# Will this change to a Trainium2 kernel pass its check?

The kernel runs 3 model parts in a row (vitl, musicgen, llama1b) on the 8 cores of one Trainium2 chip. It is written with Tile and Bass and kept as a source tree under src/, which a build step joins into one file. The check builds it, runs it in the instruction-level simulator with the race detector on, and compares the outputs with a reference. The source before the change passes.

## The change

~~~diff
--- a/src/common/rownorm.py
+++ b/src/common/rownorm.py
@@ -52,7 +52,7 @@
     warm.spin(k, spins)
     nc.tensor.wait_ge(left, 1)
     for j in range(4):
-        one = nc.tensor.transpose(ps[:, j, :], k.hn[:, j * P : (j + 1) * P], k.ident[:])
+        one = nc.tensor.transpose(ps[:, j, :], k.hn[:, j::4], k.ident[:])
     one.then_inc(turn, 1)
     v.wait_ge(turn, 1)
     for c in range(2):
--- a/src/common/stream.py
+++ b/src/common/stream.py
@@ -2,6 +2,16 @@
 from src.common.dims import P
 from src.common.order import whole
 SLOTS = 8
+def k_rows(name, src):
+    if name.endswith(("_w_ck", "_w_cv")):
+        view = src.rearrange("(p a) n -> p a n", p=P)
+        return lambda kt, n: view[:, kt : kt + n, :]
+    if src.shape[0] == 1024 and name.endswith(("_w_q", "_w_k", "_w_v", "_w_cq", "_w_up")):
+        view = src.rearrange("(c p j) n -> p c (j n)", c=2, j=4)
+        cols = src.shape[1]
+        return lambda kt, n: view if n == 8 else view[:, kt // 4, kt % 4 * cols : (kt % 4 + n) * cols]
+    view = src.rearrange("(a p) n -> p a n", p=P)
+    return lambda kt, n: view[:, kt : kt + n, :]
 class Weight:
     def __init__(self, step, cols):
         self.step, self.cols, self.by_index = step, cols, {}
@@ -24,8 +34,8 @@
             for name, pieces, *some in plan:
                 src = self.k.ins[name]
                 kts, cols = src.shape[0] // P, src.shape[1]
-                view = src.rearrange("(a p) c -> p a c", p=P)
                 step = kts // pieces
+                rows = k_rows(name, src)
                 w = self.w.setdefault(name, Weight(step, cols))
                 for i in range(*some or (0, pieces)):
                     size = step * cols * 2
@@ -36,7 +46,9 @@
                     s = self.n % SLOTS
                     if count[s]:
                         nc.sync.wait_ge(self.sem[s], 16 * count[s])
-                    nc.sync.dma_start(out=t[:], in_=view[:, i * step : (i + 1) * step, :]).then_inc(self.sem[s], 16)
+                    source = rows(i * step, step)
+                    out = t[:] if tuple(source.shape) == tuple(t.shape) else t[:].rearrange("p (c j) n -> p c (j n)", c=step // 4) if step == 8 else t[:].rearrange("p j n -> p (j n)")
+                    nc.sync.dma_start(out=out, in_=source).then_inc(self.sem[s], 16)
                     count[s] += 1
                     done[(self.sem[s], 16 * count[s])] = whole(t)
                     self.n += 1
--- a/src/common/vectors.py
+++ b/src/common/vectors.py
@@ -1,35 +1,44 @@
-from src.common.dims import F32, P
+from src.common.dims import F32, HALF, P
 from src.common.order import whole
-FIRST = (("vitl_g_a", 8), ("vitl_b_a", 8), ("vitl_b_q", 1), ("vitl_b_k", 1), ("vitl_b_v", 1))
+FIRST = ("vitl_g_a", "vitl_b_a"), (("vitl_b_q", 1), ("vitl_b_k", 1), ("vitl_b_v", 1))
 REST = (
-    ("vitl_g_m", 8), ("vitl_b_m", 8), ("vitl_b_up", 4), ("musicgen_g_a", 8), ("musicgen_b_a", 8), ("musicgen_g_c", 8), ("musicgen_b_c", 8),
-    ("musicgen_g_m", 8), ("musicgen_b_m", 8), ("llama1b_g_m", 16),
+    ("vitl_g_m", "vitl_b_m", "musicgen_g_a", "musicgen_b_a", "musicgen_g_c", "musicgen_b_c", "musicgen_g_m", "musicgen_b_m"),
+    (("vitl_b_up", 4), ("llama1b_g_m", 16)),
 )
 def load(k, group, queue, came):
-    total, tag = sum(n for _, n in group), group[0][0]
-    assert total <= P
-    rows = k.arena.place("rows_" + tag, [total, P], offset=k.arena.wide + 4096 + 256 * len(k.cols))
-    cols = k.arena.place("cols_" + tag, [P, total], F32)
-    if group is REST:
-        k.cols16 = k.arena.place("cols16", [P, total])
+    norms, others = group
+    n, total, i = 2 * len(norms), sum(r for _, r in others), len(k.cols)
+    at = k.arena.wide + 4096 + 1536 * i
+    halves, rows = k.arena.place(f"halves{i}", [n, HALF], offset=at), k.arena.place(f"rows{i}", [total, P], offset=at + 1024)
+    cols = k.arena.place(f"cols{i}", [P, 4 * n + total], F32)
+    if i:
+        k.cols16 = k.arena.place("cols16", [P, 4 * n + total])
     k.cols.append(cols)
-    k.vec_rows[tag] = rows, cols, total
-    with k.tc.tile_critical(name="vectors", done={(came, 16 * len(group)): whole(rows)}):
+    k.vec_rows.append((halves, rows))
+    with k.tc.tile_critical(name="vectors", done={(came, 16 * (len(norms) + len(others))): whole(halves, rows)}):
+        for v, name in enumerate(norms):
+            queue.dma_start(out=halves[2 * v : 2 * v + 2, :], in_=k.ins[name].rearrange("(c f) -> c f", c=2)).then_inc(came, 16)
+            k.col[name] = (cols, 8 * v)
         at = 0
-        for name, n in group:
-            queue.dma_start(out=rows[at : at + n, :], in_=k.ins[name].rearrange("(r c) -> r c", r=n)).then_inc(came, 16)
-            k.col[name] = (cols, at)
-            at += n
-def turn(k, group, bank):
-    nc, (rows, cols, total), (turned, copied) = k.nc, k.vec_rows[group[0][0]], k.s_norm[:2]
-    rest = group is REST
-    done = {(turned, 1): whole(rows, k.ident), (copied, 2 if rest else 1): whole(cols, k.banks.t[bank], *([k.cols16] if rest else []))}
+        for name, r in others:
+            queue.dma_start(out=rows[at : at + r, :], in_=k.ins[name].rearrange("(r c) -> r c", r=r)).then_inc(came, 16)
+            k.col[name] = (cols, 4 * n + at)
+            at += r
+def turn(k, i, banks):
+    nc, (halves, rows), cols, (turned, copied) = k.nc, k.vec_rows[i], k.cols[i], k.s_norm[:2]
+    n, total = halves.shape[0], rows.shape[0]
+    ps = k.banks.h(banks[0])[:, : 4 * n].rearrange("p (j v) -> p j v", j=4)
+    other = k.banks.h(banks[1])[:, :total]
+    outs = [cols, k.cols16] if i else [cols]
+    done = {(turned, 1): whole(halves, rows, k.ident), (copied, 2 * len(outs)): whole(*outs, *(k.banks.t[b] for b in banks))}
     with k.tc.tile_critical(name="vectors_turn", done=done):
-        nc.tensor.transpose(k.banks.h(bank)[:, :total], rows[:], k.ident[:total, :total]).then_inc(turned, 1)
+        for j in range(4):
+            nc.tensor.transpose(ps[:, j, :], halves[:, j::4], k.ident[:n, :n])
+        nc.tensor.transpose(other, rows[:], k.ident[:total, :total]).then_inc(turned, 1)
         nc.vector.wait_ge(turned, 1)
-        nc.vector.tensor_copy(cols[:], k.banks.h(bank)[:, :total]).then_inc(copied, 1)
-        if rest:
-            nc.vector.tensor_copy(k.cols16[:], k.banks.h(bank)[:, :total]).then_inc(copied, 1)
+        for out in outs:
+            nc.vector.tensor_copy(out[:, : 4 * n].rearrange("p (v j) -> p j v", j=4), ps).then_inc(copied, 1)
+            nc.vector.tensor_copy(out[:, 4 * n :], other).then_inc(copied, 1)
 def vec(k, name, i=0, n=1, cols=None):
     own, at = k.col[name]
     return (own if cols is None else cols)[:, at + i : at + i + n]
--- a/src/musicgen/source.py
+++ b/src/musicgen/source.py
@@ -12,7 +12,7 @@
     done |= {(mm, 1): whole(k.memT, *w[L + "w_ck"].pieces, *w[L + "w_cv"].pieces), (out, 2): whole(k.ckvOwn, k.banks.t[6])}
     with k.tc.tile_critical(name="source", done=done):
         for kt in range(MT):
-            one = nc.tensor.transpose(ps[:, kt, :], k.mem[:, kt * P : (kt + 1) * P], k.ident[:])
+            one = nc.tensor.transpose(ps[:, kt, :], k.mem[:, kt::MT], k.ident[:])
         one.then_inc(turned, 1)
         nc.vector.wait_ge(turned, 1)
         nc.vector.tensor_copy(k.memT[:], ps).then_inc(copied, 1)
--- a/src/schedule.py
+++ b/src/schedule.py
@@ -12,7 +12,7 @@
 from src.vitl import finish, inputs, norm_in
 from src.vitl import plan as vitl_plan
 def place(k):
-    k.col, k.cols, k.vec_rows = {}, [], {}
+    k.col, k.cols, k.vec_rows = {}, [], []
     vitl_plan.place(k)
     rownorm.place(k)
     heads.place(k)
@@ -39,18 +39,19 @@
     load(weights.FIRST)
     vectors.load(k, vectors.FIRST, k.nc.scalar, k.stream.sem[7])
     consts.build(k)
+    load(weights.START[:1])
     vectors.load(k, vectors.REST, k.nc.sync, k.s_kept)
     inputs.rows(k)
-    load(weights.START)
+    load(weights.START[1:])
     load(weights.VITL_OUT, (k.go, 2))
     load(weights.VITL_FEED_FORWARD, (k.go, 3))
     load(weights.VITL_FINISH, (k.go, 4))
     norm_in.run(k)
-    vectors.turn(k, vectors.FIRST, 0)
+    vectors.turn(k, 0, (0, 1))
     norm_in.gains(k)
 def vitl_layer(k):
     vitl.attention(k)
-    vectors.turn(k, vectors.REST, 4)
+    vectors.turn(k, 1, (4, 5))
     source.run(k)
     vitl.feed_forward_gains(k)
     vitl.output(k)
--- a/src/vitl/norm_in.py
+++ b/src/vitl/norm_in.py
@@ -26,7 +26,8 @@
                 nc.vector.tensor_scalar(xs[t - 1][:], xs[t - 1][:], k.vst2[:, t - 1, 0:1], k.vroot[:, t - 1 : t], ALU.subtract, ALU.mult).then_inc(norm, 1)
                 nc.tensor.wait_ge(norm, t)
                 for kt in range(KT):
-                    mm = nc.tensor.transpose(spot(k, kt)[:, (t - 1) * P : t * P], xs[t - 1][:, kt * P : (kt + 1) * P], k.ident[:])
+                    columns = xs[t - 1][:, HALF * (kt // 4) + kt % 4 : HALF * (kt // 4 + 1) : 4]
+                    mm = nc.tensor.transpose(spot(k, kt)[:, (t - 1) * P : t * P], columns, k.ident[:])
                     if t == TILES and kt % 2:
                         mm.then_inc(turn, 1)
                     if t == 1 and kt == 0:
--- a/src/vitl/plan.py
+++ b/src/vitl/plan.py
@@ -4,7 +4,7 @@
     k.xs = [ar.place(f"xs{t}", [P, D], offset=ar.big + 2 * D * t) for t in range(3)]
     k.hT = [ar.place(f"hT{kt}", [P, TOK], offset=ar.big + 6144 + 768 * kt) for kt in range(KT)]
     k.vst6, k.vst2, k.vroot = ar.place("vst6", [P, 3, 2, 6], F32), ar.place("vst2", [P, 3, 2], F32), ar.place("vroot", [P, 3], F32)
-    k.own = ar.place("own", [P, HALF], offset=ar.wide + 5120)
+    k.own = ar.place("own", [P, HALF], offset=ar.wide + 7168)
     k.bias_rows = ar.place("bias_rows", [33, D])
     k.hAll = ar.place("hAll", [P, 8, KT, OWN])
     k.mixR = ar.place("mixR", [P, 8 * OWN + PAD - OWN])
~~~

## Review

The diff moves k.own in src/vitl/plan.py from ar.wide + 5120 to ar.wide + 7168 and places halves and rows in src/common/vectors.py from ar.wide + 4096. Which tiles in src/ are placed at offsets under wide or big, and which of them overlap these bytes?

~~~text
$ grep -rnE 'arena\.wide|ar\.wide|\bwide\b|offset=' src
src/vitl/plan.py:4:    k.xs = [ar.place(f"xs{t}", [P, D], offset=ar.big + 2 * D * t) for t in range(3)]
src/vitl/plan.py:5:    k.hT = [ar.place(f"hT{kt}", [P, TOK], offset=ar.big + 6144 + 768 * kt) for kt in range(KT)]
src/vitl/plan.py:7:    k.own = ar.place("own", [P, HALF], offset=ar.wide + 5120)
src/musicgen/plan.py:5:    at = ar.wide
src/musicgen/plan.py:6:    k.mem, k.memT = ar.place("mem", [P, MT * P], offset=at), ar.place("memT", [P, MT, P], offset=at + 1536)
src/musicgen/plan.py:7:    k.ckvOwn = ar.place("ckvOwn", [P, 2, P], offset=at + 3072)
src/musicgen/plan.py:10:    k.cp, k.cpT = ar.place("cp", [P, 8, P], offset=at), ar.place("cpT", [P, 8, P], offset=at + 2048)
src/musicgen/plan.py:11:    k.cq = [ar.place(f"cq{g}", [P, KT // 2, PAD], offset=at + 4096 + 512 * g) for g in range(2)]
src/musicgen/plan.py:12:    k.cmix = ar.place("cmix", [P, KT, PAD], offset=at + 5120)
src/common/selfattn.py:8:    k.prob = [ar.place(f"prob{i}", [P, TOK], offset=at + 2304 + 768 * i) for i in range(3)]
src/common/selfattn.py:9:    k.probT = ar.place("probT", [P, 2, TILES, TOK], offset=at + 4608)
src/common/selfattn.py:10:    k.mixT = ar.place("mixT", [P, TOK], offset=at + 9216)
src/common/arena.py:9:        self.wide = self.mid + MID
src/common/arena.py:10:        self.ring = self.wide + WIDE
src/common/arena.py:12:    def place(self, name, shape, dtype=BF16, offset=None):
src/common/arena.py:20:        return self.nc.alloc_sbuf_tensor_at(name, shape, dtype, offset=offset)
src/common/rows_out.py:6:    k.rows_sent = k.arena.place("rows_sent", [P, HALF], offset=k.arena.wide + 6144)
src/common/stream.py:34:                    t = self.k.arena.place(f"{name}_{i}", [P, step, cols], offset=self.k.arena.ring + self.at)
src/common/mlp.py:9:    k.sig = [ar.place(f"sig{i}", [P, TOK], F32, offset=ar.mid + 1536 * i) for i in range(2)]
src/common/mlp.py:10:    k.hidT = ar.place("hidT", [P, HT, TOK], offset=ar.mid + 3072)
src/common/mlp.py:11:    k.part = [ar.place(f"part{g}", [P, 8, 4 * OWN], offset=ar.big + 3072 * g) for g in range(PIECES)]
src/common/mlp.py:12:    k.parts = [ar.place(f"parts{g}", [P, 8 * 4 * OWN + PAD - OWN], offset=ar.big + 6144 + 3136 * g) for g in range(PIECES)]
src/common/vectors.py:11:    rows = k.arena.place("rows_" + tag, [total, P], offset=k.arena.wide + 4096 + 256 * len(k.cols))
src/common/heads.py:7:    k.qT, k.kT = ar.place("qT", [P, TOK], offset=at), ar.place("kT", [P, TOK], offset=at + 768)
src/common/heads.py:8:    k.v = ar.place("v", [P, TILES, P], offset=at + 1536)
src/llama1b/plan.py:8:    k.uAll = ar.place("uAll", [P, 8, KT, MINE], offset=at)
src/llama1b/plan.py:9:    k.rawAll = ar.place("rawAll", [P, 8, 2 * MINE], offset=at + 3072)
src/llama1b/plan.py:10:    k.raw = ar.place("raw", [P, 2, ROWS], offset=at + 3840)
src/llama1b/plan.py:11:    k.silu = [ar.place(f"silu{i}", [P, 2, ROWS], F32, offset=at + 4224 + 768 * i) for i in range(2)]
src/llama1b/plan.py:12:    k.hid = [ar.place(f"hid{g}", [P, 4 * ROWS], offset=at + 5760 + 768 * g) for g in range(PIECES)]
src/llama1b/plan.py:13:    k.hidAll = [ar.place(f"hidAll{g}", [P, 8, 4 * ROWS], offset=ar.big + 6144 * g) for g in range(PIECES)]
src/llama1b/plan.py:14:    k.lown = ar.place("lown", [ROWS, OUT], offset=ar.wide)
~~~

The diff places tiles through k.arena.place with explicit offsets and others without. How does the arena in src/common lay out bytes, and what is the size of the region that begins at wide?

~~~text
$ cat -n src/common/arena.py | sed -n '1,60p'
1	from src.common.dims import BF16, F32, P
2	BIG, MID, WIDE, RING = 12544, 9984, 8192, 132 * 1024
3	LIMIT = 207 * 1024
4	class Arena:
5	    def __init__(self, nc, base):
6	        self.nc, self.base = nc, base
7	        self.big = base
8	        self.mid = self.big + BIG
9	        self.wide = self.mid + MID
10	        self.ring = self.wide + WIDE
11	        self.at = self.ring + RING
12	    def place(self, name, shape, dtype=BF16, offset=None):
13	        size = 2 if dtype == BF16 else 4
14	        for n in shape[1:]:
15	            size *= n
16	        if offset is None:
17	            offset = self.at
18	            self.at += (size + 63) // 64 * 64
19	        assert max(self.at, offset + size) <= LIMIT, (name, self.at)
20	        return self.nc.alloc_sbuf_tensor_at(name, shape, dtype, offset=offset)
21	class Banks:
22	    def __init__(self, nc):
23	        self.t = [nc.alloc_psum_tensor(f"bank{i}", [P, 512], F32) for i in range(8)]
24	    def f(self, i):
25	        return self.t[i][:]
26	    def h(self, i):
27	        return self.t[i][:].bitcast(BF16)
~~~

src/common/arena.py lines 2 to 11 set WIDE to 8192 bytes with ring next. By the diff halves1 begins at wide + 4096 + 1536 = 5632 and rows1 at 6656; src/common/rows_out.py line 6 puts rows_sent at wide + 6144. What does src/vitl/inputs.py load, on which queues, and where is k.own filled?

~~~text
$ cat -n src/vitl/inputs.py | sed -n '1,60p'
1	from concourse import bass
2	from src.common import rownorm
3	from src.common.dims import HALF, OWN, P, PAD
4	from src.common.order import whole
5	from src.vitl.config import L
6	def positions(k):
7	    came = k.stream.sem[4:7]
8	    with k.tc.tile_critical(name="vitl_x", done={(s, 16): whole(k.xs[t]) for t, s in enumerate(came)}):
9	        for t in range(3):
10	            k.nc.sync.dma_start(out=k.xs[t][:], in_=k.ins[L + "x"][t * P : (t + 1) * P, :]).then_inc(came[t], 16)
11	        k.nc.scalar.preload_act_table_set(rownorm.TABLE)
12	def rows(k):
13	    pool, sync, clear, came, mem = k.nc.gpsimd, k.nc.sync, k.s_pair[0], k.s_pool, k.s_rows
14	    pid = pool.partition_id()
15	    done = {(clear, 2): whole(k.mixR), (came, 32): whole(k.own), (mem, 48): whole(k.bias_rows, k.mem)}
16	    with k.tc.tile_critical(name="vitl_inputs", done=done):
17	        pool.memset(k.own[:], 0.0).then_inc(clear, 1)
18	        pool.memset(k.mixR[:, 8 * OWN :], 0.0).then_inc(clear, 1)
19	        pool.wait_ge(clear, 2)
20	        for c in range(2):
21	            own = k.ins[L + "x"][bass.ds(pid * OWN, OWN), HALF * c : HALF * (c + 1)]
22	            pool.dma_start(out=k.own[PAD * c : PAD * c + OWN, :], in_=own).then_inc(came, 16)
23	        sync.dma_start(out=k.mem[:], in_=k.ins["musicgen_mem"][:, :]).then_inc(mem, 16)
24	        for i, name in enumerate(("b_o", "b_down")):
25	            sync.dma_start(out=k.bias_rows[32 * i : 32 * i + 1, :], in_=k.ins[L + name].rearrange("(a f) -> a f", a=1)).then_inc(mem, 16)
~~~

The first listing showed k.own and rows_sent under wide, and the diff also uses s_kept, s_norm, the stream semaphores and k.go. Which lines of src/ read, write, signal or await k.own, rows_sent, s_kept, s_norm and the stream semaphores, and which lines use rows_out?

~~~text
$ grep -rnE 'k\.own\b|rows_sent|s_kept|s_norm|stream\.sem|vec_rows|cols16|rows_out|k\.cols\b' src
src/vitl/norm_in.py:40:    done[(even, 4)] += whole(k.cols[0])
src/vitl/norm_in.py:41:    done[(odd, 4)] += whole(k.cols[0])
src/vitl/inputs.py:7:    came = k.stream.sem[4:7]
src/vitl/inputs.py:15:    done = {(clear, 2): whole(k.mixR), (came, 32): whole(k.own), (mem, 48): whole(k.bias_rows, k.mem)}
src/vitl/inputs.py:17:        pool.memset(k.own[:], 0.0).then_inc(clear, 1)
src/vitl/inputs.py:22:            pool.dma_start(out=k.own[PAD * c : PAD * c + OWN, :], in_=own).then_inc(came, 16)
src/vitl/plan.py:7:    k.own = ar.place("own", [P, HALF], offset=ar.wide + 5120)
src/vitl/blocks.py:23:        heads.project(k, L, lambda kt: k.hT[kt][:], lhs, [*k.hT, k.cols[0]], (vec(k, L + "b_q"), vec(k, L + "b_k")))
src/vitl/blocks.py:24:        selfattn.attend(k, L, False, vec(k, L + "b_v"), k.cols[:1])
src/vitl/blocks.py:28:        outproj.run(k, L + "out", k.stream.w[L + "w_o"], mix_lhs(k), [k.mixR, k.own, k.bias_rows], [k.own], k.bias_rows[0:1, :], (5, 14), True, ACT.Sigmoid)
src/musicgen/blocks.py:1:from src.common import affine, exchange, heads, mlp, outproj, rows_out, selfattn
src/musicgen/blocks.py:7:    moved = k.s_kept
src/musicgen/blocks.py:24:    rows_out.send(k, 0)
src/schedule.py:2:from src.common import affine, consts, heads, mlp, outproj, rownorm, rows_out, selfattn, vectors
src/schedule.py:15:    k.col, k.cols, k.vec_rows = {}, [], {}
src/schedule.py:26:    rows_out.place(k)
src/schedule.py:40:    vectors.load(k, vectors.FIRST, k.nc.scalar, k.stream.sem[7])
src/schedule.py:42:    vectors.load(k, vectors.REST, k.nc.sync, k.s_kept)
src/schedule.py:62:    rows_out.keep(k)
src/schedule.py:83:    rows_out.keep(k)
src/schedule.py:87:    rows_out.send(k, 1)
src/schedule.py:88:    rows_out.store(k, 0)
src/schedule.py:89:    rows_out.store(k, 1)
src/common/rows_out.py:5:    (k.s_kept,) = k.sems("rows_out", "kept")
src/common/rows_out.py:6:    k.rows_sent = k.arena.place("rows_sent", [P, HALF], offset=k.arena.wide + 6144)
src/common/rows_out.py:9:    with k.tc.tile_critical(name="rows_out", done={(k.s_kept, 1): whole(k.rows_sent, k.hi)}):
src/common/rows_out.py:10:        k.nc.vector.tensor_copy(k.rows_sent[:], k.hi[:]).then_inc(k.s_kept, 1)
src/common/rows_out.py:14:        rank0.send(k, cc, slots, [k.rows_sent[PAD * c : PAD * c + OWN, :] for c in range(2)])
src/common/vectors.py:11:    rows = k.arena.place("rows_" + tag, [total, P], offset=k.arena.wide + 4096 + 256 * len(k.cols))
src/common/vectors.py:14:        k.cols16 = k.arena.place("cols16", [P, total])
src/common/vectors.py:15:    k.cols.append(cols)
src/common/vectors.py:16:    k.vec_rows[tag] = rows, cols, total
src/common/vectors.py:24:    nc, (rows, cols, total), (turned, copied) = k.nc, k.vec_rows[group[0][0]], k.s_norm[:2]
src/common/vectors.py:26:    done = {(turned, 1): whole(rows, k.ident), (copied, 2 if rest else 1): whole(cols, k.banks.t[bank], *([k.cols16] if rest else []))}
src/common/vectors.py:32:            nc.vector.tensor_copy(k.cols16[:], k.banks.h(bank)[:, :total]).then_inc(copied, 1)
src/common/affine.py:13:    done = {(mm, 1): whole(k.cols16), (scaled, KT * len(weights)): whole(*(p for w in weights for p in w.pieces)), (made, 1): whole(k.banks.t[BANK])}
src/common/affine.py:15:    done[last] = done.get(last, []) + whole(out, *([times[0]] if times else []), k.cols[1])
src/common/affine.py:19:                one = nc.tensor.matmul(ps[:, i : i + 1], w.at(kt)[:, m * P : (m + 1) * P], vec(k, bias, kt, 1, k.cols16), start=kt == 0, stop=kt == KT - 1)
src/common/rownorm.py:13:    k.s_norm = k.sems("norm", "st root left turn out raw")
src/common/rownorm.py:28:    nc, v, y, (st, root, left, turn, out, _) = k.nc, k.nc.vector, k.banks.f(Y), k.s_norm
(44 lines in all)
~~~

The diff reorders load and vectors.load in src/schedule.py and places turn 1 after vitl.attention. In what order do the layers and the loads run there?

~~~text
$ cat -n src/schedule.py | sed -n '1,80p'
1	from src import weights
2	from src.common import affine, consts, heads, mlp, outproj, rownorm, rows_out, selfattn, vectors
3	from src.common.stream import Stream
4	from src.llama1b import combine, down, gate_up
5	from src.llama1b import plan as llama_plan
6	from src.llama1b import rows as llama_rows
7	from src.musicgen import blocks as musicgen
8	from src.musicgen import cross
9	from src.musicgen import plan as musicgen_plan
10	from src.musicgen import source
11	from src.vitl import blocks as vitl
12	from src.vitl import finish, inputs, norm_in
13	from src.vitl import plan as vitl_plan
14	def place(k):
15	    k.col, k.cols, k.vec_rows = {}, [], {}
16	    vitl_plan.place(k)
17	    rownorm.place(k)
18	    heads.place(k)
19	    selfattn.place(k)
20	    outproj.place(k)
21	    affine.place(k)
22	    mlp.place(k)
23	    finish.place(k)
24	    musicgen_plan.place(k)
25	    llama_plan.place(k)
26	    rows_out.place(k)
27	    k.stream = Stream(k)
28	    k.go, k.s_pool = k.sems("stream", "go pool")
29	def run(k):
30	    place(k)
31	    with k.tc.manual_schedule():
32	        start(k)
33	        vitl_layer(k)
34	        musicgen_layer(k)
35	        llama_layer(k)
36	def start(k):
37	    load = k.stream.load
38	    inputs.positions(k)
39	    load(weights.FIRST)
40	    vectors.load(k, vectors.FIRST, k.nc.scalar, k.stream.sem[7])
41	    consts.build(k)
42	    vectors.load(k, vectors.REST, k.nc.sync, k.s_kept)
43	    inputs.rows(k)
44	    load(weights.START)
45	    load(weights.VITL_OUT, (k.go, 2))
46	    load(weights.VITL_FEED_FORWARD, (k.go, 3))
47	    load(weights.VITL_FINISH, (k.go, 4))
48	    norm_in.run(k)
49	    vectors.turn(k, vectors.FIRST, 0)
50	    norm_in.gains(k)
51	def vitl_layer(k):
52	    vitl.attention(k)
53	    vectors.turn(k, vectors.REST, 4)
54	    source.run(k)
55	    vitl.feed_forward_gains(k)
56	    vitl.output(k)
57	    vitl.feed_forward(k)
58	    musicgen.head_gains(k)
59	    with vitl.opened_h(k) as cc:
60	        finish.run(k)
61	        vitl.gather_h(k, cc)
62	    rows_out.keep(k)
63	    k.stream.load(weights.MUSICGEN_HEADS, (k.go, 5))
64	def musicgen_layer(k):
65	    musicgen.attention(k)
66	    musicgen.query_gains(k)
67	    k.stream.load(weights.MUSICGEN_OUT, (k.go, 6))
68	    musicgen.output(k)
69	    cross.queries(k)
70	    k.stream.load(weights.MUSICGEN_FEED_FORWARD, (k.go, 7))
71	    cross.attend(k)
72	    musicgen.cross_output(k)
73	    musicgen.feed_forward_gains(k)
74	    tiles = [(name, kt) for name in ("w_gate", "w_up") for kt in range(8)]
75	    combine.run(k, tiles[:11])
76	    musicgen.feed_forward(k)
77	    combine.run(k, tiles[11:])
78	    k.stream.load(weights.LLAMA_ROWS, (k.go, 8))
79	def llama_layer(k):
80	    with llama_rows.opened(k) as cc:
~~~

src/vitl/inputs.py lines 7 to 10 use stream semaphores 4 to 6 for xs, and pool fills k.own. src/schedule.py lines 37 to 50 show vectors on semaphore 7 before the START load, which the diff splits. How does src/common/stream.py count each semaphore and gate a load?

~~~text
$ cat -n src/common/stream.py | sed -n '1,60p'
1	from src.common.arena import RING
2	from src.common.dims import P
3	from src.common.order import whole
4	SLOTS = 8
5	class Weight:
6	    def __init__(self, step, cols):
7	        self.step, self.cols, self.by_index = step, cols, {}
8	    @property
9	    def pieces(self):
10	        return [self.by_index[i] for i in sorted(self.by_index)]
11	    def piece(self, kt):
12	        return self.by_index[kt // self.step]
13	    def at(self, kt):
14	        return self.piece(kt)[:, kt % self.step, :]
15	class Stream:
16	    def __init__(self, k):
17	        self.k, self.at, self.n, self.w = k, 0, 0, {}
18	        self.sem = k.sems("stream", " ".join(f"s{i}" for i in range(SLOTS)))
19	    def load(self, plan, hold=None):
20	        nc, done, count = self.k.nc, {}, [0] * SLOTS
21	        with self.k.tc.tile_critical(name="stream", done=done):
22	            if hold is not None:
23	                nc.sync.wait_ge(*hold)
24	            for name, pieces, *some in plan:
25	                src = self.k.ins[name]
26	                kts, cols = src.shape[0] // P, src.shape[1]
27	                view = src.rearrange("(a p) c -> p a c", p=P)
28	                step = kts // pieces
29	                w = self.w.setdefault(name, Weight(step, cols))
30	                for i in range(*some or (0, pieces)):
31	                    size = step * cols * 2
32	                    if self.at + size > RING:
33	                        self.at = 0
34	                    t = self.k.arena.place(f"{name}_{i}", [P, step, cols], offset=self.k.arena.ring + self.at)
35	                    self.at += size
36	                    s = self.n % SLOTS
37	                    if count[s]:
38	                        nc.sync.wait_ge(self.sem[s], 16 * count[s])
39	                    nc.sync.dma_start(out=t[:], in_=view[:, i * step : (i + 1) * step, :]).then_inc(self.sem[s], 16)
40	                    count[s] += 1
41	                    done[(self.sem[s], 16 * count[s])] = whole(t)
42	                    self.n += 1
43	                    w.by_index[i] = t
~~~

rows_sent is written on vector in src/common/rows_out.py line 10, in keep, after turn of REST. The split of START depends on its first entry. Which matrices stand in FIRST and START, with how many pieces, and which names does the new k_rows permute?

~~~text
$ cat -n src/weights.py | sed -n '1,60p'
1	from src.llama1b.config import L as LLAMA
2	from src.musicgen.config import L as MUSICGEN
3	from src.vitl.config import L as VITL
4	HEADS, OUT, FEED_FORWARD = (("w_q", 1), ("w_k", 1), ("w_v", 1)), ("w_o", 4), (("w_up", 2), ("w_down", 2))
5	def named(layer, *entries):
6	    return tuple((layer + name, *rest) for name, *rest in entries)
7	FIRST = named(VITL, *HEADS)
8	START = named(VITL, OUT) + named(MUSICGEN, ("w_ck", 1), ("w_cv", 1)) + named(VITL, *FEED_FORWARD) + named(MUSICGEN, *HEADS)
9	VITL_OUT = named(MUSICGEN, (*OUT, 0, 2))
10	VITL_FEED_FORWARD = named(MUSICGEN, (*OUT, 2, 4), ("w_cq", 4))
11	VITL_FINISH = named(MUSICGEN, ("w_co", 4, 0, 3))
12	MUSICGEN_HEADS = named(MUSICGEN, ("w_co", 4, 3, 4), *FEED_FORWARD) + named(LLAMA, ("w_gate", 8, 0, 2))
13	MUSICGEN_OUT = named(LLAMA, ("w_gate", 8, 2, 8), ("w_up", 8, 0, 7))
14	MUSICGEN_FEED_FORWARD = named(LLAMA, ("w_up", 8, 7, 8), ("w_down", 8, 0, 5))
15	LLAMA_ROWS = named(LLAMA, ("w_down", 8, 5, 8))
~~~

The diff changes the transposes in src/vitl/norm_in.py and adds bank 1 to the turn that follows it. Which banks does norm_in hold, who signals their release, and which gains read k.cols[0]?

~~~text
$ cat -n src/vitl/norm_in.py | sed -n '1,60p'
1	from src.common.dims import ACT, ALU, D, HALF, KT, P, TOK
2	from src.common import rownorm, warm
3	from src.common.order import whole
4	from src.common.vectors import vec
5	from src.vitl.config import L
6	TILES = TOK // P
7	def spot(k, kt):
8	    return k.banks.h(3 + kt // 2)[:, kt % 2 * TOK : (kt % 2 + 1) * TOK]
9	def run(k):
10	    nc, xs, (st, root, norm, turn) = k.nc, k.xs, k.s_mlp[:4]
11	    done = {(st, 9): whole(k.vst6), (root, 6): whole(k.vst2, k.eps), (norm, 3): whole(k.vroot)}
12	    done |= {(turn, n + 1): whole(k.banks.t[3 + n], *(xs if n == 3 else [])) for n in range(4)}
13	    done[(turn, 4)] += warm.spun(k)
14	    with k.tc.tile_critical(name="vitl_norm_in", done=done):
15	        warm.spin(k, 12)
16	        for t in range(TILES + 1):
17	            if t < TILES:
18	                for c in range(2):
19	                    nc.vector.bn_stats(k.vst6[:, t, c, :], xs[t][:, c * HALF : (c + 1) * HALF]).then_inc(st, 1)
20	                nc.vector.wait_ge(st, 3 * t + 2)
21	                nc.vector.bn_aggr(k.vst2[:, t, :], k.vst6[:, t]).then_inc(st, 1)
22	                nc.scalar.wait_ge(st, 3 * t + 3)
23	                rownorm.inverse_root(k, k.vroot[:, t : t + 1], k.vst2[:, t, 1:2], root, 2 * t)
24	            if t:
25	                nc.vector.wait_ge(root, 2 * t)
26	                nc.vector.tensor_scalar(xs[t - 1][:], xs[t - 1][:], k.vst2[:, t - 1, 0:1], k.vroot[:, t - 1 : t], ALU.subtract, ALU.mult).then_inc(norm, 1)
27	                nc.tensor.wait_ge(norm, t)
28	                for kt in range(KT):
29	                    mm = nc.tensor.transpose(spot(k, kt)[:, (t - 1) * P : t * P], xs[t - 1][:, kt * P : (kt + 1) * P], k.ident[:])
30	                    if t == TILES and kt % 2:
31	                        mm.then_inc(turn, 1)
32	                    if t == 1 and kt == 0:
33	                        mm.then_inc(k.go, 1)
34	                if t < TILES:
35	                    warm.spin(k, 5)
36	def gains(k):
37	    nc, (even, odd) = k.nc, k.s_mlp[4:6]
38	    done = {(even, n + 1): whole(k.hT[4 * (n // 2) + n % 2], k.banks.t[3 + n // 2 * 2]) for n in range(4)}
39	    done |= {(odd, n + 1): whole(k.hT[4 * (n // 2) + 2 + n % 2], k.banks.t[4 + n // 2 * 2]) for n in range(4)}
40	    done[(even, 4)] += whole(k.cols[0])
41	    done[(odd, 4)] += whole(k.cols[0])
42	    with k.tc.tile_critical(name="vitl_gains", done=done):
43	        for kt in range(KT):
44	            gain, bias = vec(k, L + "g_a", kt), vec(k, L + "b_a", kt)
45	            if kt // 2 % 2:
46	                nc.scalar.activation(k.hT[kt][:], spot(k, kt), ACT.Identity, bias=bias, scale=gain).then_inc(odd, 1)
47	            else:
48	                nc.vector.tensor_scalar(k.hT[kt][:], spot(k, kt), gain, bias, ALU.mult, ALU.add).then_inc(even, 1)
~~~

The lines of src/common/stream.py show that count restarts with each load; from src/weights.py START[:1] is w_o on semaphores 3 to 6, and START[1:] comes back to 3 and 4 for w_down. The transposes of norm_in go to banks 3 to 6. How does Tile treat a semaphore that a later tile_critical uses again?

~~~text
$ grep -rnE 'tile_critical|critical.*sem|sem_clear|done' docs
(library or docs, not printed)
~~~

The new k_rows permutes w_q, w_k, w_v, w_cq and w_up with 1024 rows plus w_ck and w_cv. Which transposes and which holders of the transposed activations or gains are there in src/?

~~~text
$ grep -rnE '\.transpose\(|k\.hn\b|k\.hAll\b|vec\(k|k\.memT|affine\.|rownorm\.(run|row|norm)|k\.mem\b|def (sems|whole)' src
src/vitl/norm_in.py:29:                    mm = nc.tensor.transpose(spot(k, kt)[:, (t - 1) * P : t * P], xs[t - 1][:, kt * P : (kt + 1) * P], k.ident[:])
src/vitl/norm_in.py:44:            gain, bias = vec(k, L + "g_a", kt), vec(k, L + "b_a", kt)
src/vitl/inputs.py:15:    done = {(clear, 2): whole(k.mixR), (came, 32): whole(k.own), (mem, 48): whole(k.bias_rows, k.mem)}
src/vitl/inputs.py:23:        sync.dma_start(out=k.mem[:], in_=k.ins["musicgen_mem"][:, :]).then_inc(mem, 16)
src/vitl/plan.py:9:    k.hAll = ar.place("hAll", [P, 8, KT, OWN])
src/vitl/finish.py:7:    done |= rownorm.norm_done(k) | rownorm.pair_done(k, False)
src/vitl/finish.py:11:        rownorm.norm(k, k.s_fold, 14)
src/vitl/blocks.py:6:    return lambda kt: k.hAll[:, :, kt, :]
src/vitl/blocks.py:12:    exchange.gather(cc, 0, exchange.flat(k.hAll), exchange.flat(k.hOwn))
src/vitl/blocks.py:19:    return exchange.opened(k, [exchange.flat(k.hAll)])
src/vitl/blocks.py:23:        heads.project(k, L, lambda kt: k.hT[kt][:], lhs, [*k.hT, k.cols[0]], (vec(k, L + "b_q"), vec(k, L + "b_k")))
src/vitl/blocks.py:24:        selfattn.attend(k, L, False, vec(k, L + "b_v"), k.cols[:1])
src/vitl/blocks.py:31:    affine.fold(k, [L + "w_up"], (L + "g_m", L + "b_m"), k.hid_bias[0], vec(k, L + "b_up", 0, mlp.HT), (k.hid_bias[1], 1.702))
src/vitl/blocks.py:34:        mlp.run(k, L, hT_all(k), [k.hAll], True, 3)
src/musicgen/cross.py:68:                one = nc.tensor.transpose(turned(g)[:, i, :], k.cp[:, m, :], k.ident[:])
src/musicgen/source.py:11:    done = {(turned, 1): whole(k.mem, k.ident), (copied, 1): whole(k.banks.t[5])}
src/musicgen/source.py:12:    done |= {(mm, 1): whole(k.memT, *w[L + "w_ck"].pieces, *w[L + "w_cv"].pieces), (out, 2): whole(k.ckvOwn, k.banks.t[6])}
src/musicgen/source.py:15:            one = nc.tensor.transpose(ps[:, kt, :], k.mem[:, kt * P : (kt + 1) * P], k.ident[:])
src/musicgen/source.py:18:        nc.vector.tensor_copy(k.memT[:], ps).then_inc(copied, 1)
src/musicgen/source.py:22:                a, b = w[L + name].at(kt), k.memT[:, kt, :]
src/musicgen/plan.py:6:    k.mem, k.memT = ar.place("mem", [P, MT * P], offset=at), ar.place("memT", [P, MT, P], offset=at + 1536)
src/musicgen/blocks.py:9:    done[(moved, 8)] += whole(k.hAll)
src/musicgen/blocks.py:13:            k.nc.gpsimd.tensor_copy(out, k.hAll[:, :, kt, :]).then_inc(moved, 1)
src/musicgen/blocks.py:15:    affine.fold(k, [L + "w_q", L + "w_k", L + "w_v"], (L + "g_a", L + "b_a"), k.head_bias)
src/musicgen/blocks.py:21:        heads.project(k, L, common_blocks.hT_all(k), lhs, [k.hAll, *k.hT, k.head_bias], bias[:2], 14, True)
src/musicgen/blocks.py:26:    affine.fold(k, [L + "w_cq"], (L + "g_c", L + "b_c"), k.cq_bias)
src/musicgen/blocks.py:35:    affine.fold(k, [L + "w_up"], (L + "g_m", L + "b_m"), k.hid_bias[0])
src/musicgen/blocks.py:38:        mlp.run(k, L, common_blocks.hT_all(k), [k.hAll], False, 16)
src/schedule.py:21:    affine.place(k)
src/common/selfattn.py:49:            one = nc.tensor.transpose(turned(u)[:, r, :], p(u)[:, r * P : (r + 1) * P], k.ident[:])
src/common/order.py:1:def whole(*tensors):
src/common/vectors.py:28:        nc.tensor.transpose(k.banks.h(bank)[:, :total], rows[:], k.ident[:total, :total]).then_inc(turned, 1)
src/common/vectors.py:33:def vec(k, name, i=0, n=1, cols=None):
src/common/outproj.py:9:    done |= rownorm.norm_done(k) | rownorm.pair_done(k)
src/common/outproj.py:19:        rownorm.norm(k, rows, spins[1])
src/common/affine.py:19:                one = nc.tensor.matmul(ps[:, i : i + 1], w.at(kt)[:, m * P : (m + 1) * P], vec(k, bias, kt, 1, k.cols16), start=kt == 0, stop=kt == KT - 1)
src/common/affine.py:28:                nc.vector.tensor_scalar(w.at(kt), w.at(kt), vec(k, gain, kt), None, ALU.mult).then_inc(scaled, 1)
src/common/context.py:7:    def sems(self, prefix, names):
src/common/rownorm.py:11:    k.hn, k.hi, k.lo = (ar.place(n, [P, HALF]) for n in ("hn", "hi", "lo"))
src/common/rownorm.py:50:    v.tensor_scalar(k.hn[:], y, column(7), k.root[:], ALU.subtract, ALU.mult).then_inc(left, 1)
(48 lines in all)
~~~

The grep in docs pointed to docs/trainium-docs/programming-models/02-tile.md: values in done count from the entry of a section, so sections may share a semaphore. How does Tile order the w_o increments on semaphores 3 and 4 with the second load?

~~~text
$ cat -n docs/trainium-docs/programming-models/02-tile.md | sed -n '130,180p'
(library or docs, not printed)
~~~

hAll readers index kt directly in src/vitl/blocks.py line 6 and src/musicgen/blocks.py line 13, while affine uses w.at(kt) with vec at kt. The diff strides k.hn by 4 in rownorm. Into which kt slots do the transposed halves go?

~~~text
$ cat -n src/common/rownorm.py | sed -n '8,80p'
8	    ar = k.arena
9	    k.st6, k.stats, k.swap = ar.place("st6", [P, 6], F32), ar.place("stats", [P, 8], F32), ar.place("swap", [P, 2], F32)
10	    k.root = ar.place("root", [P, 1], F32)
11	    k.hn, k.hi, k.lo = (ar.place(n, [P, HALF]) for n in ("hn", "hi", "lo"))
12	    k.hOwn = ar.place("hOwn", [P, KT, OWN])
13	    k.s_norm = k.sems("norm", "st root left turn out raw")
14	    k.s_pair = k.sems("pair", "hi lo")
15	def seed(k, terms, bias=None):
16	    y = k.banks.f(Y)
17	    for i, t in enumerate(terms):
18	        k.nc.tensor.matmul(y, k.ident[:], t[:], start=i == 0, stop=False)
19	    if bias is not None:
20	        at = bias.base_partition()
21	        for c in range(2):
22	            k.nc.tensor.matmul(y[PAD * c : PAD * (c + 1), :], k.ones[at : at + 1, :PAD], bias[:, HALF * c : HALF * (c + 1)], start=False, stop=False)
23	def inverse_root(k, out, var, sem, at):
24	    k.nc.scalar.activation(out, var, ACT.Ln, bias=k.eps[: out.shape[0], :]).then_inc(sem, 1)
25	    k.nc.scalar.wait_ge(sem, at + 1)
26	    k.nc.scalar.activation(out, out, ACT.Exp, scale=-0.5).then_inc(sem, 1)
27	def norm(k, ready, spins=0):
28	    nc, v, y, (st, root, left, turn, out, _) = k.nc, k.nc.vector, k.banks.f(Y), k.s_norm
29	    column = lambda i, n=1: k.stats[:, i : i + n]
30	    low, high = slice(0, PAD), slice(PAD, P)
31	    v.wait_ge(ready, 1)
32	    v.bn_stats(k.st6[:], y).then_inc(st, 1)
33	    v.wait_ge(st, 1)
34	    v.bn_aggr(column(0, 2), k.st6[:]).then_inc(st, 1)
35	    v.wait_ge(st, 2)
36	    v.tensor_copy(k.swap[low, :], k.stats[high, 0:2]).then_inc(st, 1)
37	    v.tensor_copy(k.swap[high, :], k.stats[low, 0:2]).then_inc(st, 1)
38	    v.wait_ge(st, 4)
39	    v.tensor_tensor(column(4), column(0), k.swap[:, 0:1], ALU.subtract).then_inc(st, 1)
40	    v.tensor_tensor(column(2, 2), column(0, 2), k.swap[:], ALU.add).then_inc(st, 1)
41	    v.wait_ge(st, 6)
42	    v.scalar_tensor_tensor(column(5), column(4), 0.25, column(4), ALU.mult, ALU.mult).then_inc(st, 1)
43	    v.wait_ge(st, 7)
44	    v.scalar_tensor_tensor(column(6), column(3), 0.5, column(5), ALU.mult, ALU.add).then_inc(st, 1)
45	    v.tensor_scalar(column(7), column(2), 0.5, None, ALU.mult).then_inc(st, 1)
46	    nc.scalar.wait_ge(st, 8)
47	    inverse_root(k, k.root[:], column(6), root, 0)
48	    v.wait_ge(st, 9)
49	    v.wait_ge(root, 2)
50	    v.tensor_scalar(k.hn[:], y, column(7), k.root[:], ALU.subtract, ALU.mult).then_inc(left, 1)
51	    ps = k.banks.h(TURNED)[:, :HALF].rearrange("p (j r) -> p j r", j=4)
52	    warm.spin(k, spins)
53	    nc.tensor.wait_ge(left, 1)
54	    for j in range(4):
55	        one = nc.tensor.transpose(ps[:, j, :], k.hn[:, j * P : (j + 1) * P], k.ident[:])
56	    one.then_inc(turn, 1)
57	    v.wait_ge(turn, 1)
58	    for c in range(2):
59	        v.tensor_copy(k.hOwn[:, 4 * c : 4 * c + 4, :], ps[:, :, PAD * c : PAD * c + OWN]).then_inc(out, 1)
60	def norm_done(k):
61	    st, root, left, turn, out, _ = k.s_norm
62	    return {
63	        (st, 9): whole(k.st6, k.swap), (root, 2): whole(k.eps), (left, 1): whole(k.stats, k.root), (turn, 1): whole(k.hn) + warm.spun(k),
64	        (out, 2): whole(k.hOwn, k.banks.t[TURNED]),
65	    }
66	def pair(k, low=True):
67	    nc, y, (hi, lo) = k.nc, k.banks.f(Y), k.s_pair
68	    nc.scalar.wait_ge(k.s_norm[2], 1)
69	    nc.scalar.copy(k.hi[:], y).then_inc(hi, 1)
70	    if low:
71	        nc.vector.wait_ge(hi, 1)
72	        nc.vector.tensor_tensor(k.lo[:], y, k.hi[:], ALU.subtract).then_inc(lo, 1)
73	def pair_done(k, low=True):
74	    hi, lo = k.s_pair
75	    return {(hi, 1): [], (lo, 1): whole(k.hi, k.lo, k.banks.t[Y])} if low else {(hi, 1): whole(k.hi, k.banks.t[Y])}
~~~

The docs page says that values in done count from the section's entry. src/common/rownorm.py lines 58 to 59 put half c and group j in slot 4c + j of hOwn.

## Verdict

1. The change reorders contraction rows, loads gains as halves, moves own and splits START.
2. Memory: halves0 4096 to 5120, rows0 to 5376, halves1 5632 to 6656, rows1 to 6912, own 7168 to 8192 = WIDE (src/common/arena.py line 2). Own, which pool fills in src/vitl/inputs.py lines 17 to 22, meets neither. Rows_sent (6144) shares bytes with halves1 and rows1; vector writes it in keep, after turn 1, where vector awaits turned.
3. Semaphores: w_o uses 3 to 6, w_down 3 and 4 again. The old body awaited count[s]; now w_o and w_down stand in two sections, and the order of their increments on 3 and 4 is left to Tile. That asks that w_o has landed, so a cycle is unlikely.
4. Banks: the transposes of norm_in use 3 to 6; turns list both their banks in done. The holders of 4 and 5 in attention were not read; Tile's waits likely cover them.
5. Values, the heaviest risk: weight slot kt = 4c + j, partition p is row 512c + 4p + j. Norm_in takes that column, rownorm lines 58 to 59 fill slot 4c + j, vectors write column 4(2v + c) + j = 8v + kt, and affine pairs w.at(kt) with vec. Source pairs row 6p + kt, if MT is 6, on both sides. Llama names keep the old order; its input path was not read. Likely correct.

Forecast: passes.

## The check

~~~text
tile_stack_vitl_musicgen_llama1b.py: 38 modules, 1207 lines
Relative error of output 0 in the simulator: 3.785e-03
Relative error of output 1 in the simulator: 5.756e-03
Relative error of output 2 in the simulator: 6.730e-03
1 passed
~~~

## What the pass rests on

The check passed, with relative errors up to 6.730e-03. The verdict lines showed own moved clear of the longer vector rows. What does the check report when only that offset in src/vitl/plan.py line 7 goes back to 5120?

The offset 7168 of own keeps it off the loaded vectors. At 5120 it covers bytes 5120 to 6144 of wide, which hold rows0 (5120 to 5376) and part of halves1 (5632 to 6656). vectors.load is traced before inputs.rows, whose memset and DMA fill own, and both turns come later. An order between these accesses saves no bytes, so the transpose of rows0 in turn 0 should read bytes last written through own, which the check should report as a conflicting read.

~~~diff
--- a/src/vitl/plan.py
+++ b/src/vitl/plan.py
@@ -4,7 +4,7 @@
     k.xs = [ar.place(f"xs{t}", [P, D], offset=ar.big + 2 * D * t) for t in range(3)]
     k.hT = [ar.place(f"hT{kt}", [P, TOK], offset=ar.big + 6144 + 768 * kt) for kt in range(KT)]
     k.vst6, k.vst2, k.vroot = ar.place("vst6", [P, 3, 2, 6], F32), ar.place("vst2", [P, 3, 2], F32), ar.place("vroot", [P, 3], F32)
-    k.own = ar.place("own", [P, HALF], offset=ar.wide + 7168)
+    k.own = ar.place("own", [P, HALF], offset=ar.wide + 5120)
     k.bias_rows = ar.place("bias_rows", [33, D])
     k.hAll = ar.place("hAll", [P, 8, KT, OWN])
     k.mixR = ar.place("mixR", [P, 8 * OWN + PAD - OWN])
~~~

Bad read: the build should succeed, and the simulator should stop at the transpose of rows0 in src/common/vectors.py turn, naming rows0 as potentially conflicting with own. Likely no deadlock and no race report.

~~~text
tile_stack_vitl_musicgen_llama1b.py: 38 modules, 1207 lines
Relative error of output 0 in the simulator: 1.738e+00
Relative error of output 1 in the simulator: 1.964e+00
Relative error of output 2 in the simulator: 1.899e+00
E   AssertionError: relative error 1.738263e+00 > 2e-2 in output 0
E   assert 1.7382625464951675 < 0.02
1 failed
~~~

## Why

In src/vitl/plan.py the changed kernel places own at wide + 7168 to 8192, clear of rows0 (5120 to 5376) and halves1 (5632 to 6656) from src/common/vectors.py, and the check passed. With 5120 alone restored, own covers rows0 and part of halves1; src/schedule.py traces its fill after their loads and before their transposes, and output 0 had relative error 1.738e+00. The runs do not isolate the share of either tile. The try's forecast slipped at the form of failure: no conflicting read was reported, and the comparison failed on wrong values. In these runs the kernel held where own shared no bytes with vector tiles whose loads are traced before its fill and whose transposes after, and failed where it did.

Read before the verdict: src/common/arena.py:1-60, src/vitl/inputs.py:1-60, src/schedule.py:1-80, src/common/stream.py:1-60, src/weights.py:1-60, src/vitl/norm_in.py:1-60, docs/trainium-docs/programming-models/02-tile.md:130-180, src/common/rownorm.py:8-80.
